# Will this change to a Trainium2 kernel pass its check?

The kernel runs 4 model parts in a row (deberta, vae, musicgen, opt350) on the 8 cores of one Trainium2 chip. It is written with Tile and Bass and kept as a source tree under src/, which a build step joins into one file. The check builds it, runs it in the instruction-level simulator with the race detector on, and compares the outputs with a reference. The source before the change passes.

## The change

~~~diff
--- a/src/deberta/attention.py
+++ b/src/deberta/attention.py
@@ -1,6 +1,7 @@
 from concourse import mybir
 from src.common.gemm import backwards
 from src.deberta.config import HEADS, TOKENS
+from src.deberta.qkv import keep_values, value_pairs
 ALU, ACT = mybir.AluOpType, mybir.ActivationFunctionType
 LOWEST = -3.0e38
 UNITS = 5 * HEADS
@@ -50,6 +51,8 @@
     def turn(self, u):
         if u < UNITS:
             self.pe.after(self.act, self.at["exp"][u])
+        if u == 0:
+            self.pe.after(self.act, max(self.at.pop(("v", 6)), self.at.pop(("v", 7))))
         if u > 0:
             self.pe.after(self.dve, max(self.at["keep_a"].get(u - 1, 0), self.at["send"].get(u - 4, 0)))
         if u < UNITS:
@@ -71,6 +74,14 @@
         self.pe.after(self.dve, self.at["out"][u])
         ps = self.arena.bank_bf(6)[p0:128, 512:640]
         self.at["turn_out"][u] = self.pe.up(self.nc.tensor.transpose(ps, self.d.mix[:, i, c0:c0 + 128 - p0], self.k.consts.eye[:]))
+    def values(self, i, bank):
+        ps = self.arena.bank(bank)[:, 0:384]
+        if ("v", bank) in self.at:
+            self.pe.after(self.act, self.at["v", bank])
+        for out, lhsT, rhs, start, stop in value_pairs(self.d, i, ps):
+            mm = self.nc.tensor.matmul(out, lhsT, rhs, start=start, stop=stop)
+        self.act.after(self.pe, self.pe.up(mm))
+        self.at["v", bank] = self.act.up(keep_values(self.nc.scalar.copy, self.d, i, ps))
     def keep_a(self, u):
         self.dve.after(self.pe, self.at["turn_out"].get(u - 3, self.at["turn_a"][u]))
         if u > 1:
@@ -113,6 +124,11 @@
         live = lambda back: 0 <= n - back < UNITS
         if live(-1):
             self.score(n + 1)
+        if n == 0:
+            self.values(4, 6)
+            self.values(6, 7)
+        if n == 1:
+            self.values(8, 6)
         if live(0):
             self.top(n)
             self.negate(n)
@@ -139,7 +155,8 @@
         s.dve.last(d.mixA, d.mix, d.b, *d.s, *d.pT, *d.win, d.small, psum)
         s.act.last(*d.s, *d.p, *d.pT, d.small, psum)
         s.pool.last(d.small)
-        s.pe.last(*d.qT, *d.kT, *d.p, *d.pT, d.v, d.mix, k.consts.eye, psum)
+        s.pe.last(*d.qT, *d.kT, *d.p, *d.pT, d.v, d.mix, d.xT, d.w_qkv[2], k.consts.eye, psum)
+        s.act.last(d.v)
     send_early()
     with k.sections.open("d_attend_end") as s:
         a.enter(s)
--- a/src/deberta/qkv.py
+++ b/src/deberta/qkv.py
@@ -4,6 +4,13 @@
 from src.deberta.config import DIM, KB, QUERIES, TOKENS
 ALU, ACT = mybir.AluOpType, mybir.ActivationFunctionType
 CHUNKS = ((0, 512), (512, 1024), (1024, 1280))
+def value_pairs(d, i, ps):
+    for j in range(2):
+        for a in range(KB):
+            lhsT = d.xT[:, a, 128 * (i + j):128 * (i + j) + 128]
+            yield ps[:, 192 * j:192 * j + 192], lhsT, d.w_qkv[2][:, a, :], a == 0, a == KB - 1
+def keep_values(copy, d, i, ps):
+    return copy(d.v[:, i:i + 2, :], ps.rearrange("p (n c) -> p n c", c=192))
 class Project:
     def __init__(self, k, d, s):
         self.k, self.d, self.s, self.nc = k, d, s, k.nc
@@ -52,14 +59,8 @@
             d.kT[half][0:rows, c0:c1], ps[0:rows], ACT.Identity, bias=d.b[0:rows, 3 * half + 1:3 * half + 2])
         self.group(c1 - c0, needs, pairs, keep, self.act)
     def values(self, i):
-        d, heads = self.d, lambda t: t.rearrange("p (n c) -> p n c", c=192)
-        def pairs(ps):
-            for j in range(2):
-                for a in range(KB):
-                    lhsT = d.xT[:, a, 128 * (i + j):128 * (i + j) + 128]
-                    yield heads(ps)[:, j, :], lhsT, d.w_qkv[2][:, a, :], a == 0, a == KB - 1
-        keep = lambda ps: self.nc.vector.tensor_copy(d.v[:, i:i + 2, :], heads(ps))
-        self.group(384, [self.kept[i], self.kept[i + 1]], pairs, keep, self.dve)
+        keep = lambda ps: keep_values(self.nc.vector.tensor_copy, self.d, i, ps)
+        self.group(384, [self.kept[i], self.kept[i + 1]], lambda ps: value_pairs(self.d, i, ps), keep, self.dve)
     def queries(self, half, c0, c1, needs):
         d, rows = self.d, 128 - 64 * half
         w = d.w_qkv[0][:, :, 128 * half:128 * half + rows]
@@ -88,9 +89,7 @@
         p.turn(6)
         p.keys(1, 0)
         p.turn(7)
-        p.values(4)
         p.turn(8)
-        p.values(6)
         p.turn(9)
         p.keys(0, 1)
         for steps, n in (p.kept[i] for i in (7, 9)):
@@ -98,7 +97,6 @@
         p.dve.after(p.dve)
         picked = p.pick()
         p.keys(1, 1)
-        p.values(8)
         p.keys(0, 2)
         p.keys(1, 2)
         for half in range(2):
--- a/src/opt350/attention.py
+++ b/src/opt350/attention.py
@@ -3,11 +3,12 @@
 from src.common.gemm import accumulate
 from src.opt350.config import B, KB, PAST, SCALE
 ALU, ACT = mybir.AluOpType, mybir.ActivationFunctionType
+def clear(k, o):
+    k.nc.gpsimd.memset(o.q_diag[:], 0.0)
+    k.nc.gpsimd.memset(o.ones[:], 1.0)
 def turn_keys(k, o):
     nc = k.nc
     with k.sections.open("o_keys") as s:
-        s.pool.up(nc.gpsimd.memset(o.q_diag[:], 0.0))
-        s.pool.up(nc.gpsimd.memset(o.ones[:], 1.0))
         for j in range(3):
             ps = k.arena.bank_bf(3 + j).rearrange("p (i l t) -> p i l t", i=4, l=2)
             for i in range(4):
@@ -17,7 +18,6 @@
                         mm = nc.tensor.transpose(ps[64 * h:64 * h + 64, i, l, :], block, k.consts.eye[:])
             s.act.after(s.pe, s.pe.up(mm))
             s.act.up(nc.scalar.copy(o.kT[:, 4 * j:4 * j + 4], ps))
-        s.pool.last(o.q_diag, o.ones)
         s.pe.last(o.k_past, k.consts.eye, k.arena.psum)
         s.act.last(o.kT, k.arena.psum)
 def project(k, s, o):
--- a/src/opt350/layer.py
+++ b/src/opt350/layer.py
@@ -1,14 +1,15 @@
 from src.common.exchange import Exchange
 from src.opt350 import tail
-def load(k, o):
-    for n, t in (("k", o.k_past), ("v", o.v_past)):
-        source = k.ins[f"opt350_{n}_past"][:, :, :, :].rearrange("(g i) h (n l) e -> g n i h (l e)", g=2, l=2)
-        k.stream.load(t, *((t[64 * g:64 * g + 64], source[g]) for g in range(2)))
-    k.stream.load(o.w["o"], (o.w["o"][:], k.ins["opt350_w_o"][:, :]))
-    for n in ("q", "k", "v", "up"):
-        k.stream.rows(o.w[n], k.ins["opt350_w_" + n][:, :])
-def load_down(k, o):
-    k.stream.rows(o.w["down"], k.ins["opt350_w_down"][:, :])
+def load(k, o, *names):
+    for n in names:
+        if n in ("k_past", "v_past"):
+            t = getattr(o, n)
+            source = k.ins["opt350_" + n][:, :, :, :].rearrange("(g i) h (n l) e -> g n i h (l e)", g=2, l=2)
+            k.stream.load(t, *((t[64 * g:64 * g + 64], source[g]) for g in range(2)))
+        elif n == "o":
+            k.stream.load(o.w["o"], (o.w["o"][:], k.ins["opt350_w_o"][:, :]))
+        else:
+            k.stream.rows(o.w[n], k.ins["opt350_w_" + n][:, :])
 def run(k, o, prepare_ride, ride):
     flat = [part[:].rearrange("p a t -> p (a t)") for part in o.part]
     with Exchange(k, [o.got[0][:], o.got[1][:], ride[0]], 3) as x:
--- a/src/schedule.py
+++ b/src/schedule.py
@@ -42,10 +42,27 @@
     return Params(k, layer, vectors, PARAMS + 512 * slot, k.side)
 def between(k, m, o):
     musicgen.load(k, m, "down")
-    opt350.load(k, o)
+    opt350.load(k, o, "k_past")
     k.consts.cast()
     for p in (k.vp, k.mp, k.op):
         p.turn(7)
+def beside_vae(k, d, e, m, o):
+    def first():
+        ffn.turn_back(k, d)
+        k.stream.hold(e.norms[0].got[:])
+        opt350.load(k, o, "v_past")
+    def second():
+        embed.keys_of_memory(k, m)
+        k.stream.hold(e.norms[1].got[:])
+        opt350.load(k, o, "q", "k", "v", "o")
+    def third():
+        opt_attention.turn_keys(k, o)
+        k.stream.hold(e.norms[2].got[:])
+        opt350.load(k, o, "up")
+    def fourth():
+        opt_attention.clear(k, o)
+        opt350.load(k, o, "down")
+    return first, second, third, fourth
 def run(tc, ins, outs):
     with ExitStack() as stack:
         stack.enter_context(tc.manual_schedule())
@@ -73,10 +90,7 @@
         k.mp = params(k, "m", "musicgen_", MUSICGEN_VECTORS, 2)
         k.op = params(k, "o", "opt350_", OPT_VECTORS, 3)
         deberta.feed_forward(k, d, lambda: musicgen.load(k, m, "mem", "co", "up"), lambda: between(k, m, o))
-        vae.run(k, e, d.y0T, lambda: ffn.turn_back(k, d))
-        opt350.load_down(k, o)
-        embed.keys_of_memory(k, m)
-        opt_attention.turn_keys(k, o)
+        vae.run(k, e, d.y0T, beside_vae(k, d, e, m, o))
         only = dict(cond=nc.sync.partition_id() == 0)
         stores = [lambda: deberta.store_output(k, d, only), lambda: vae_attention.store_output(k, e, only)]
         musicgen.run(k, m, e.rows, o.xT, [vae_attention.home(e), deberta.home(d)], stores)
--- a/src/vae/attention.py
+++ b/src/vae/attention.py
@@ -29,7 +29,7 @@
 def keys(k, v):
     nc, g, psum = k.nc, v.norms[2], k.arena.psum
     with k.sections.open("v_keys") as s:
-        keep_warm(k, 6, 18)
+        keep_warm(k, 6, 4)
         done = groupnorm.combine(k, s, v, 2, k.vp.span("g_at", KB), k.vp.span("b_at", KB))
         keep_warm(k, 6, 8)
         ready = []
--- a/src/vae/conv.py
+++ b/src/vae/conv.py
@@ -28,7 +28,7 @@
     gain, bias = (k.vp.span(name + "_r" + str(n + 1), KB) for name in ("g", "b"))
     with k.sections.open(f"v_conv{n}") as s:
         pe, act, dve = s.pe, s.act, s.dve
-        keep_warm(k, 6, 18)
+        keep_warm(k, 6, 18 if n == 0 else 6)
         done = groupnorm.combine(k, s, v, n, gain, bias)
         edges.pick(k, s, v, g)
         act.after(dve, done)
--- a/src/vae/layer.py
+++ b/src/vae/layer.py
@@ -9,18 +9,20 @@
             k.stream.load(w, (w[:], k.ins["vae_w_" + n][:, :, :].rearrange("j (a p) c -> p j a c", p=128)))
         else:
             k.stream.rows(v.w[n], k.ins["vae_w_" + n][:, :])
-def run(k, v, y0T, beside_first):
+def run(k, v, y0T, beside):
     got = [g.got for g in v.norms]
     with Exchange(k, [got[0][:], got[1][:], got[2][:], v.got_k[:], v.got_v[:], v.rows[:]], 6) as x:
         conv.prepare(k, v)
         conv.first_stats(k, v, y0T)
         x.gather(0, got[0][:], v.norms[0].pay[:])
         tables.load(k, tables.SILU)
-        beside_first()
+        beside[0]()
         conv.first(k, v, y0T)
         x.gather(1, got[1][:], v.norms[1].pay[:])
+        beside[1]()
         conv.second(k, v, y0T)
         x.gather(2, got[2][:, :, 0:STATS], v.norms[2].pay[:, 0:STATS])
+        beside[2]()
         attention.keys(k, v)
         x.gather(3, v.got_k[:].rearrange("p r b t -> p r (b t)"), v.kT[:].rearrange("p b t -> p (b t)"), hold=True)
         attention.values(k, v)
@@ -28,4 +30,5 @@
         attention.queries(k, v)
         attention.attend(k, v)
         x.hand_over(5, v.rows[:], v.odd[:])
+        beside[3]()
 
~~~

## Review

The change moves three value projections of DeBERTa into attention, and spreads OPT loads over the VAE phase. Which order and guards does src/schedule.py set for loads, holds and sections?

~~~text
$ cat -n src/schedule.py | sed -n '1,80p'
1	from contextlib import ExitStack
2	from src.common import tables
3	from src.common.arena import Arena
4	from src.common.consts import Consts
5	from src.common.map import PARAMS
6	from src.common.params import Params
7	from src.common.section import Sections
8	from src.common.stream import Stream
9	from src.deberta import ffn
10	from src.deberta import layer as deberta
11	from src.deberta import load as deberta_load
12	from src.deberta.config import VECTORS as DEBERTA_VECTORS
13	from src.deberta.plan import Plan as DebertaPlan
14	from src.musicgen import embed, mlp
15	from src.musicgen import layer as musicgen
16	from src.musicgen.config import VECTORS as MUSICGEN_VECTORS
17	from src.musicgen.plan import Plan as MusicgenPlan
18	from src.opt350 import attention as opt_attention
19	from src.opt350 import layer as opt350
20	from src.opt350.config import VECTORS as OPT_VECTORS
21	from src.opt350.plan import Plan as OptPlan
22	from src.vae import attention as vae_attention
23	from src.vae import edges
24	from src.vae import layer as vae
25	from src.vae.config import VECTORS as VAE_VECTORS
26	from src.vae.plan import Plan as VaePlan
27	class Kernel:
28	    def __init__(self, tc, ins, outs, stack):
29	        self.tc, self.nc, self.ins, self.outs = tc, tc.nc, ins, outs
30	        self.arena = Arena(tc, stack)
31	        self.consts = Consts(self.nc, self.arena, 0)
32	        self.sections = Sections(tc, self.nc)
33	        self.stream = Stream(tc, self.nc.sync, "stream", 8)
34	        self.start = Stream(tc, self.nc.scalar, "start", 2)
35	        self.side = Stream(tc, self.nc.gpsimd, "side", 4)
36	    def read_index(self):
37	        self.parity_v = self.nc.vector.partition_id() % 2
38	        self.rank_g = self.nc.gpsimd.partition_id()
39	        self.parity_g = self.rank_g % 2
40	def params(k, layer, prefix, names, slot):
41	    vectors = [(n, k.ins[prefix + n] if n != "time" else k.ins[prefix + n][0, :]) for n in names]
42	    return Params(k, layer, vectors, PARAMS + 512 * slot, k.side)
43	def between(k, m, o):
44	    musicgen.load(k, m, "down")
45	    opt350.load(k, o)
46	    k.consts.cast()
47	    for p in (k.vp, k.mp, k.op):
48	        p.turn(7)
49	def run(tc, ins, outs):
50	    with ExitStack() as stack:
51	        stack.enter_context(tc.manual_schedule())
52	        k = Kernel(tc, ins, outs, stack)
53	        nc = k.nc
54	        d, e, m, o = DebertaPlan(k.arena), VaePlan(k.arena), MusicgenPlan(k.arena), OptPlan(k.arena)
55	        k.read_index()
56	        k.consts.load_eye(k.start)
57	        deberta_load.first(k, d)
58	        tables.load(k, tables.LN_EXP)
59	        nc.gpsimd.keepalive_nop([nc.gpsimd.lower_ap(d.x[3][:])])
60	        deberta_load.second(k, d)
61	        k.stream.hold(d.win[2][:])
62	        deberta_load.third(k, d)
63	        k.dp = params(k, "d", "deberta_", DEBERTA_VECTORS, 0)
64	        vae.load(k, e, "c1", "c2")
65	        deberta.project_and_mix(k, d)
66	        k.stream.hold(d.gotB[64:128])
67	        vae.load(k, e, *"kvqo")
68	        musicgen.load(k, m, "ck", "cv", "q", "k", "v", "o", "cq")
69	        k.dp.turn(7)
70	        edges.load(k, e)
71	        k.consts.load_rest(k.side)
72	        k.vp = params(k, "v", "vae_", VAE_VECTORS, 1)
73	        k.mp = params(k, "m", "musicgen_", MUSICGEN_VECTORS, 2)
74	        k.op = params(k, "o", "opt350_", OPT_VECTORS, 3)
75	        deberta.feed_forward(k, d, lambda: musicgen.load(k, m, "mem", "co", "up"), lambda: between(k, m, o))
76	        vae.run(k, e, d.y0T, lambda: ffn.turn_back(k, d))
77	        opt350.load_down(k, o)
78	        embed.keys_of_memory(k, m)
79	        opt_attention.turn_keys(k, o)
80	        only = dict(cond=nc.sync.partition_id() == 0)
~~~

Which PSUM banks do score and turn use in DeBERTa attention?

~~~text
$ cat -n src/deberta/attention.py | sed -n '1,80p'
1	from concourse import mybir
2	from src.common.gemm import backwards
3	from src.deberta.config import HEADS, TOKENS
4	ALU, ACT = mybir.AluOpType, mybir.ActivationFunctionType
5	LOWEST = -3.0e38
6	UNITS = 5 * HEADS
7	EARLY = 3
8	STEPS = ("score", "top", "neg", "exp", "turn_a", "turn_b", "keep_a", "keep_b", "mix", "out", "turn_out", "send")
9	class Attention:
10	    def __init__(self, k, d):
11	        self.k, self.d, self.nc, self.arena = k, d, k.nc, k.arena
12	        self.at = {name: {} for name in STEPS}
13	    def enter(self, s):
14	        self.pe, self.act, self.dve, self.pool = s.pe, s.act, s.dve, s.pool
15	        self.at = {name: dict.fromkeys(steps, 0) for name, steps in self.at.items()}
16	    def scores(self, u):
17	        return self.arena.bank(3 * (u % 2), 3)
18	    def score(self, u):
19	        h, i = divmod(u, 5)
20	        p0 = 64 * (h % 2)
21	        qT, kT = self.d.qT[h // 2][p0:p0 + 64, 128 * i:128 * i + 128], self.d.kT[h // 2][p0:p0 + 64, :]
22	        if u > 1:
23	            self.pe.after(self.dve, self.at["top"][u - 2])
24	        if u > 5:
25	            self.pe.after(self.dve, self.at["out"][u - 6])
26	        for c0, c1 in ((0, 512), (512, 1024), (1024, 1280)):
27	            mm = self.nc.tensor.matmul(self.scores(u)[:, c0:c1], qT, kT[:, c0:c1], start=True, stop=True)
28	        self.at["score"][u] = self.pe.up(mm)
29	    def top(self, u):
30	        d, (h, i) = self.d, divmod(u, 5)
31	        self.dve.after(self.pe, self.at["mix"][u - 4] if u > 3 else self.at["score"][u])
32	        if u > 1:
33	            self.dve.after(self.act, self.at["exp"][u - 2])
34	        win = d.win[h][:, 1024 - 256 * i:1024 - 256 * i + TOKENS]
35	        self.at["top"][u] = self.dve.up(self.nc.vector.tensor_tensor_reduce(
36	            d.s[u % 2][:], self.scores(u)[:, 0:TOKENS], win, 1.0, LOWEST, ALU.add, ALU.max, d.small[:, u, 0:1]))
37	    def negate(self, u):
38	        small = self.d.small
39	        self.pool.after(self.dve, self.at["top"][u])
40	        self.at["neg"][u] = self.pool.up(self.nc.gpsimd.tensor_scalar(small[:, u, 1:2], small[:, u, 0:1], -1.0, None, ALU.mult))
41	    def exp(self, u):
42	        d = self.d
43	        self.act.after(self.pool, self.at["neg"][u])
44	        if u > 1:
45	            self.act.after(self.pe, self.at["turn_b"][u - 2])
46	        self.at["exp"][u] = self.act.up(self.nc.scalar.activation(
47	            d.p[u % 2][:], d.s[u % 2][:], ACT.Exp, bias=d.small[:, u, 1:2], accum_out=d.small[:, u, 2:3]))
48	    def turned(self, bank, n):
49	        return self.arena.bank_bf(bank)[:, 0:128 * n].rearrange("p (a t) -> p a t", t=128)
50	    def turn(self, u):
51	        if u < UNITS:
52	            self.pe.after(self.act, self.at["exp"][u])
53	        if u > 0:
54	            self.pe.after(self.dve, max(self.at["keep_a"].get(u - 1, 0), self.at["send"].get(u - 4, 0)))
55	        if u < UNITS:
56	            self.turn_blocks(u, "turn_a", self.turned(6, EARLY), 0)
57	        if u >= 8:
58	            self.turn_out(u - 3)
59	        if u < UNITS:
60	            if u > 0:
61	                self.pe.after(self.act, self.at["keep_b"][u - 1])
62	            self.turn_blocks(u, "turn_b", self.turned(7, 10 - EARLY), EARLY)
63	    def turn_blocks(self, u, name, ps, first):
64	        for r in range(ps.shape[1]):
65	            block = self.d.p[u % 2][:, 128 * (first + r):128 * (first + r) + 128]
66	            mm = self.nc.tensor.transpose(ps[:, r, :], block, self.k.consts.eye[:])
67	        self.at[name][u] = self.pe.up(mm)
68	    def turn_out(self, u):
69	        h, i = divmod(u, 5)
70	        c0, p0 = (0, 0) if h == 1 else (128, 64)
71	        self.pe.after(self.dve, self.at["out"][u])
72	        ps = self.arena.bank_bf(6)[p0:128, 512:640]
73	        self.at["turn_out"][u] = self.pe.up(self.nc.tensor.transpose(ps, self.d.mix[:, i, c0:c0 + 128 - p0], self.k.consts.eye[:]))
74	    def keep_a(self, u):
75	        self.dve.after(self.pe, self.at["turn_out"].get(u - 3, self.at["turn_a"][u]))
76	        if u > 1:
77	            self.dve.after(self.pe, self.at["mix"][u - 2])
78	        self.at["keep_a"][u] = self.dve.up(self.nc.vector.tensor_copy(self.d.pT[u % 2][:, 0:EARLY, :], self.turned(6, EARLY)))
79	    def keep_b(self, u):
80	        self.act.after(self.pe, self.at["turn_b"][u])
~~~

Which steps does the main loop run per index n, and which tensors does the end of the section release?

~~~text
$ cat -n src/deberta/attention.py | sed -n '80,150p'
80	        self.act.after(self.pe, self.at["turn_b"][u])
81	        if u > 1:
82	            self.act.after(self.pe, self.at["mix"][u - 2])
83	        self.at["keep_b"][u] = self.act.up(self.nc.scalar.copy(self.d.pT[u % 2][:, EARLY:10, :], self.turned(7, 10 - EARLY)))
84	    def mix(self, u):
85	        d, h = self.d, u // 5
86	        self.pe.after(self.dve, self.at["keep_a"][u])
87	        self.pe.after(self.act, self.at["keep_b"][u])
88	        if u > 3:
89	            self.pe.after(self.dve, self.at["out"][u - 4])
90	        for r in range(10):
91	            mm = self.nc.tensor.matmul(self.mixed(u), d.pT[u % 2][:, r, :], d.v[:, r, 64 * h:64 * h + 64], start=r == 0, stop=r == 9)
92	        self.at["mix"][u] = self.pe.up(mm)
93	    def mixed(self, u):
94	        return self.scores(u)[:, TOKENS:TOKENS + 64]
95	    def out(self, u):
96	        d, (h, i) = self.d, divmod(u, 5)
97	        inv = d.small[:, u, 3:4]
98	        self.dve.after(self.act, self.at["exp"][u])
99	        self.dve.up(self.nc.vector.reciprocal(inv, d.small[:, u, 2:3]))
100	        self.dve.after(self.pe, self.at["mix"][u])
101	        self.dve.after(self.dve)
102	        self.at["out"][u] = self.dve.up(self.nc.vector.tensor_scalar(d.mix[:, i, 64 * h:64 * h + 64], self.mixed(u), inv, None, ALU.mult))
103	    def send(self, u):
104	        h, i = divmod(u, 5)
105	        rows = slice(0, 128) if h == 1 else slice(64, 128)
106	        ps = backwards(self.arena.bank_bf(6)[rows, 512:640])
107	        to = (self.d.mixA if h == 1 else self.d.mixB)[rows]
108	        to, q = (to[:, :, 0:16], 16) if i == 0 else (to[:, 2 * i - 2:2 * i, 16:80], 64)
109	        self.dve.after(self.pe, self.at["turn_out"][u])
110	        bias = self.d.b[rows, 2:3] if h == 1 else self.d.b[rows, 5:6]
111	        self.at["send"][u] = self.dve.up(self.nc.vector.tensor_scalar(to, ps.rearrange("p (s q) -> p s q", q=q), bias, None, ALU.add))
112	    def tick(self, n):
113	        live = lambda back: 0 <= n - back < UNITS
114	        if live(-1):
115	            self.score(n + 1)
116	        if live(0):
117	            self.top(n)
118	            self.negate(n)
119	        if live(1):
120	            self.exp(n - 1)
121	        if n >= 2:
122	            self.turn(n - 2)
123	        if live(4):
124	            self.out(n - 4)
125	        if live(2):
126	            self.keep_a(n - 2)
127	            self.keep_b(n - 2)
128	        if live(5) and n >= 10:
129	            self.send(n - 5)
130	        if live(3):
131	            self.mix(n - 3)
132	def attend(k, d, send_early):
133	    a, psum = Attention(k, d), k.arena.psum
134	    with k.sections.open("d_attend") as s:
135	        a.enter(s)
136	        a.score(0)
137	        for n in range(UNITS):
138	            a.tick(n)
139	        s.dve.last(d.mixA, d.mix, d.b, *d.s, *d.pT, *d.win, d.small, psum)
140	        s.act.last(*d.s, *d.p, *d.pT, d.small, psum)
141	        s.pool.last(d.small)
142	        s.pe.last(*d.qT, *d.kT, *d.p, *d.pT, d.v, d.mix, k.consts.eye, psum)
143	    send_early()
144	    with k.sections.open("d_attend_end") as s:
145	        a.enter(s)
146	        for n in range(UNITS, UNITS + 5):
147	            a.tick(n)
148	        s.dve.last(d.mixB, d.mix, d.b, *d.pT, d.small, psum)
149	        s.act.last(d.s[0], d.p[0], *d.pT, d.small, psum)
150	        s.pe.last(*d.p, *d.pT, d.v, d.mix, k.consts.eye, psum)
~~~

The diff puts values at ticks 0 and 1 ahead of turn(0), and its pops empty both keys before enter runs again. Hazards: d.xT and d.w_qkv[2] kept alive longer, count orders, late memsets. Where does the DeBERTa plan place its tiles?

~~~text
$ cat -n src/deberta/plan.py | sed -n '1,54p'
1	from src.common.arena import BF, F32
2	from src.common.map import DEBERTA_DOWN, DEBERTA_TOKENS, DEBERTA_UP, VAE_WORK
3	from src.deberta.config import HALF, HB, KB, MINE, QUERIES, TOKENS, WINDOW
4	class Plan:
5	    def __init__(self, arena):
6	        at = arena.place
7	        self.w_up = [at(f"d_w_up{i}", [128, KB, 768], BF, DEBERTA_UP + 9_216 * i) for i in range(4)]
8	        self.w_down = [at(f"d_w_down{i}", [128, 6, KB * 128], BF, DEBERTA_DOWN + 9_216 * i) for i in range(4)]
9	        o = DEBERTA_TOKENS
10	        self.xT = at("d_xT", [128, KB, TOKENS], BF, o)
11	        self.x = [at(f"d_x{i}", [128, 2, KB * 128], BF, o + 15_360 + 3_072 * i) for i in range(5)]
12	        self.s = [at(f"d_s{i}", [128, TOKENS], F32, o + 15_360 + 5_120 * i) for i in range(2)]
13	        self.p = [at(f"d_p{i}", [128, TOKENS], BF, o + 25_600 + 2_560 * i) for i in range(2)]
14	        o += 30_720
15	        self.w_qkv = [at(f"d_w_{n}", [128, KB, 192], BF, o + 2_304 * i) for i, n in enumerate("qkv")]
16	        o += 6_912
17	        self.kT = [at(f"d_kT{i}", [128, TOKENS], BF, o + 2_560 * i) for i in range(2)]
18	        o += 5_120
19	        self.qT = [at(f"d_qT{i}", [128, QUERIES], BF, o + 1_280 * i) for i in range(2)]
20	        self.v = at("d_v", [128, TOKENS // 128, 192], BF, o + 2_560)
21	        self.mix = at("d_mix", [128, 5, 192], BF, o + 6_400)
22	        o += 8_320
23	        self.win = [at(f"d_win{h}", [128, WINDOW], BF, o + 4_608 * h) for h in range(3)]
24	        o += 13_824
25	        self.pT = [at(f"d_pT{i}", [128, 10, 128], BF, o + 2_560 * i) for i in range(2)]
26	        self.xqT = at("d_xqT", [128, KB, QUERIES], BF, o)
27	        o += 7_680
28	        self.mixA = at("d_mixA", [128, 8, HALF], BF, o)
29	        self.mixB = at("d_mixB", [128, 8, HALF], BF, o + 1_280)
30	        self.gotA = at("d_gotA", [128, 8, HALF], BF, o + 2_560)
31	        self.gotB = at("d_gotB", [128, 8, HALF], BF, o + 3_840)
32	        o += 5_120
33	        self.small = at("d_small", [128, 15, 4], F32, o)
34	        self.b_rows = at("d_b_rows", [3, 192], BF, o + 256)
35	        self.b = at("d_b", [128, 6], F32, o + 640)
36	        o += 672
37	        self.w_oA = at("d_w_oA", [128, 4, KB * 128], BF, o)
38	        self.w_oB = at("d_w_oB", [128, 2, KB * 128], BF, o + 6_144)
39	        o += 9_216
40	        self.xoT = at("d_xoT", [128, KB, MINE], BF, o)
41	        self.end = o + 1_920
42	        o = DEBERTA_TOKENS
43	        self.z = at("d_z", [128, KB, MINE], F32, o)
44	        self.work = at("d_work", [128, KB, MINE], F32, o + 3_840)
45	        self.x1 = at("d_x1", [128, KB, MINE], F32, o + 7_680)
46	        self.x1b = at("d_x1b", [128, KB, MINE], BF, o + 13_440)
47	        o += 15_360
48	        self.sq = at("d_sq", [128, KB, MINE], BF, o + 10_240)
49	        self.zb = at("d_zb", [128, KB, MINE], BF, o + 12_160)
50	        self.hid = at("d_hid", [128, HB, MINE], BF, o)
51	        self.stat = at("d_stat", [128, MINE], F32, o + 7_680)
52	        self.y0T = at("d_y0T", [128, KB, MINE], BF, o + 8_320)
53	        self.y0 = at("d_y0", [HALF, 2, KB * 128], BF, o)
54	        self.home = at("d_home", [HALF, 8, 2, KB * 128], BF, VAE_WORK)
~~~

The map of bytes decides what shares d.xT, d.w_qkv and the OPT weights. What are the addresses?

~~~text
$ grep -rnE . src/common/map.py
1:PARAMS = 5_376
2:EDGES = 7_424
3:VAE_WEIGHTS = 7_936
4:MUSICGEN_WORK = VAE_WEIGHTS
5:OPT_WORK = 33_408
6:DEBERTA_UP = VAE_WEIGHTS + 40_960
7:OPT_WEIGHTS = DEBERTA_UP
8:MUSICGEN_DOWN = OPT_WEIGHTS + 16_384
9:DEBERTA_DOWN = DEBERTA_UP + 36_864
10:VAE_WORK = DEBERTA_DOWN
11:DEBERTA_TOKENS = DEBERTA_DOWN + 36_864
12:OPT_DOWN = DEBERTA_TOKENS
13:OPT_TURNED = DEBERTA_TOKENS + 8_192
14:HOME_1 = DEBERTA_TOKENS + 18_432
15:DEBERTA_HEADS = DEBERTA_TOKENS + 30_720
16:MUSICGEN_WEIGHTS = DEBERTA_HEADS
~~~

The OPT plan decides what each late load and each late memset overwrites. Where does each OPT tile lie?

~~~text
$ grep -rnE . src/opt350/plan.py
1:from src.common.arena import BF, F32
2:from src.common.map import OPT_DOWN, OPT_TURNED, OPT_WEIGHTS, OPT_WORK
3:from src.opt350.config import B, DIM, HB, HID, KB, PAST
4:class Plan:
5:    def __init__(self, arena):
6:        at, o = arena.place, OPT_WEIGHTS
7:        self.w = {n: at(f"o_w_{n}", [128, KB, 128], BF, o + 2_048 * i) for i, n in enumerate("qkv")}
8:        self.w["o"] = at("o_w_o", [128, DIM], BF, o + 6_144)
9:        self.w["up"] = at("o_w_up", [128, KB, HID], BF, o + 8_192)
10:        self.w["down"] = at("o_w_down", [128, HB, DIM], BF, OPT_DOWN)
11:        self.k_past = at("o_k_past", [128, B // 2, 2, 128], BF, o + 24_576)
12:        self.v_past = at("o_v_past", [128, B // 2, 2, 128], BF, o + 30_720)
13:        self.kT = at("o_kT", [128, B // 2, 2, 128], BF, OPT_TURNED)
14:        o = OPT_WORK
15:        self.xT = at("o_xT", [128, KB, B], BF, o)
16:        self.q = at("o_q", [128, B], F32, o + 384)
17:        self.k = at("o_k", [128, B], F32, o + 480)
18:        self.v = at("o_v", [128, B], F32, o + 576)
19:        self.q_two = at("o_q_two", [128, B, 2], F32, o + 672)
20:        self.qk = at("o_qk", [128, B, 2], F32, o + 864)
21:        self.q_diag = at("o_q_diag", [128, B, 2 * B], BF, o + 1_056)
22:        o += 3_360
23:        self.p = at("o_p", [2 * B, PAST + 1], F32, o)
24:        self.p16 = at("o_p16", [2 * B, PAST], BF, o + 544)
25:        self.pT = at("o_pT", [128, 2, 2 * B], BF, o + 1_216 + 6_912)
26:        self.new = at("o_new", [2 * B, B], F32, o + 896)
27:        self.small = at("o_small", [128, 4], F32, o + 992)
28:        self.ones = at("o_ones", [128, 1], F32, o + 1_024)
29:        self.vnew = at("o_vnew", [128, B], F32, o + 1_056)
30:        self.mix = at("o_mix", [128, B], BF, o + 1_152)
31:        self.part = [at(f"o_part{i}", [128, KB, B], BF, o + 1_216 + 384 * i) for i in range(2)]
32:        self.got = [at(f"o_got{i}", [128, 8, KB * B], BF, o + 1_984 + 3_072 * i) for i in range(2)]
33:        o += 8_320
34:        self.z = at("o_z", [128, KB, B], F32, o)
35:        self.work = at("o_work", [128, KB, B], F32, o + 768)
36:        self.x1 = at("o_x1", [128, KB, B], F32, o + 1_536)
37:        self.sq = at("o_sq", [128, KB, B], BF, o + 2_304)
38:        self.zb = at("o_zb", [128, KB, B], BF, OPT_WORK + 2_400)
39:        self.x1b = at("o_x1b", [128, KB, B], BF, o + 2_688)
40:        self.stat = at("o_stat", [128, B], F32, o + 3_072)
(42 lines in all)
~~~

The VAE plan decides which VAE tiles share bytes with OPT tiles. Where does each VAE tile lie?

~~~text
$ grep -rnE . src/vae/plan.py
1:from src.common.arena import BF, F32
2:from src.common.map import EDGES, HOME_1, VAE_WEIGHTS, VAE_WORK
3:from src.vae.config import DIM, KB, MINE, PAY, RUN
4:class Norm:
5:    def __init__(self, at, n, o):
6:        self.pay = at(f"v_pay{n}", [128, PAY], F32, o)
7:        self.got = at(f"v_got{n}", [128, 8, PAY], F32, o + 128)
8:        self.sums = at(f"v_sums{n}", [128, 2 * KB], F32, o + 896)
9:        self.mean = at(f"v_mean{n}", [128, 2, KB], F32, o + 928)
10:        self.t = at(f"v_t{n}", [128, 3, KB], F32, o + 960)
11:        self.a = at(f"v_a{n}", [128, KB], F32, o + 1_024)
12:        self.b = at(f"v_b{n}", [128, KB], F32, o + 1_056)
13:class Plan:
14:    def __init__(self, arena):
15:        at, o = arena.place, VAE_WEIGHTS
16:        self.w_c = [at(f"v_w_c{i}", [128, 3, KB, DIM], BF, o + 12_288 * i) for i in range(2)]
17:        o += 24_576
18:        self.w = {n: at(f"v_w_{n}", [128, KB, DIM], BF, o + 4_096 * i) for i, n in enumerate("qkvo")}
19:        o = VAE_WORK
20:        self.got_k = at("v_got_k", [128, 8, KB, MINE], BF, o)
21:        self.got_v = at("v_got_v", [128, 8, DIM], BF, o + 8_192)
22:        o += 16_384
23:        self.norms = [Norm(at, n, o + 1_088 * n) for n in range(3)]
24:        o += 3_264
25:        self.h = at("v_h", [128, KB, 2, RUN + 2], BF, o)
26:        self.y = at("v_y", [128, KB, MINE], F32, o + 1_056)
27:        self.x1 = at("v_x1", [128, KB, MINE], F32, o + 3_104)
28:        o += 5_152
29:        self.edge = at("v_edge", [128, 4, 32], F32, EDGES)
30:        self.picked = at("v_picked", [128, KB, 4, 32], F32, o)
31:        self.ends = at("v_ends", [128, KB, 4], F32, o + 2_048)
32:        self.valid = at("v_valid", [128, 4], F32, o + 2_112)
33:        self.b_time = at("v_b_time", [128, KB], F32, o + 2_144)
34:        self.top = at("v_top", [128, 4], F32, o + 2_176)
35:        self.q = at("v_q", [128, KB, MINE], BF, o)
36:        self.h3 = at("v_h3", [128, KB, MINE], BF, o + 1_024)
37:        o += 2_208
38:        self.kT = at("v_kT", [128, KB, MINE], BF, o)
39:        self.v = at("v_v", [128, DIM], BF, o + 1_024)
40:        self.junk = at("v_junk", [128, 2, KB, MINE], BF, o + 2_048)
(48 lines in all)
~~~

The plans put OPT q_diag and ones over the VAE weights and OPT keys over DeBERTa tokens. Which tiles of MusicGen lie over the OPT weights, the OPT key tile or the bytes of q_diag?

~~~text
$ cat -n src/musicgen/plan.py | sed -n '1,43p'
1	from src.common.arena import BF, F32
2	from src.common.map import MUSICGEN_DOWN, MUSICGEN_WEIGHTS, MUSICGEN_WORK
3	from src.musicgen.config import DIM, HB, HID, KB, MB, MEM, T, TAIL
4	class Plan:
5	    def __init__(self, arena):
6	        at, o = arena.place, MUSICGEN_WEIGHTS
7	        self.w = {n: at(f"m_w_{n}", [128, KB, 128], BF, o + 2_048 * i) for i, n in enumerate(("q", "k", "v", "cq"))}
8	        o += 8_192
9	        self.w |= {n: at(f"m_w_{n}", [128, MB, 128], BF, o + 1_536 * i) for i, n in enumerate(("ck", "cv"))}
10	        o += 3_072
11	        self.w |= {n: at(f"m_w_{n}", [128, KB, DIM], BF, o + 16_384 * i) for i, n in enumerate(("o", "co"))}
12	        o += 32_768
13	        self.w["up"] = at("m_w_up", [128, KB, HID], BF, o)
14	        self.mem = at("m_mem", [128, MEM], BF, o + 8_192)
15	        self.memT = at("m_memT", [128, MB, T], BF, o + 9_728)
16	        self.ckT = at("m_ckT", [128, T], BF, o + 11_264)
17	        self.cv = at("m_cv", [128, 128], BF, o + 11_520)
18	        self.w["down"] = at("m_w_down", [128, HB, DIM], BF, MUSICGEN_DOWN)
19	        o = MUSICGEN_WORK
20	        self.x = at("m_x", [T, DIM], F32, o)
21	        self.xn = at("m_xn", [T, DIM], BF, o + 4_096)
22	        self.hT = at("m_hT", [128, KB, T], BF, o + 6_144)
23	        o += 8_192
24	        self.qT = at("m_qT", [128, T], BF, o)
25	        self.kT = at("m_kT", [128, T], BF, o + 256)
26	        self.v = at("m_v", [128, 128], BF, o + 512)
27	        self.s = at("m_s", [T, 2, T], F32, o + 768)
28	        self.p = at("m_p", [T, 2, T], BF, o + 1_792)
29	        self.pT = at("m_pT", [T, 2, T], BF, o + 2_304)
30	        self.mix = [at(f"m_mix{i}", [128, T], BF, o + 2_816 + 256 * i) for i in range(2)]
31	        self.got = [at(f"m_got{i}", [128, 8, T], BF, o + 3_328 + 2_048 * i) for i in range(2)]
32	        self.small = at("m_small", [128, 24], F32, o + 7_424)
33	        self.soft = at("m_soft", [128, 4, 2], F32, o + 7_520)
34	        o += 7_552
35	        self.hid = at("m_hid", [128, HB, T], BF, o)
36	        self.part = at("m_part", [T, DIM], BF, o + 1_024)
37	        self.tail = at("m_tail", [128, KB, TAIL], BF, o + 3_072)
38	        self.got_tail = at("m_got_tail", [128, 8, KB * TAIL], BF, o + 3_456)
39	        self.xT_tail = at("m_xT_tail", [128, KB, TAIL], F32, o + 6_528)
40	        o += 7_296
41	        self.got_rows = at("m_got_rows", [128, DIM], BF, o)
42	        self.y2_mine = at("m_y2_mine", [16, DIM], BF, MUSICGEN_WORK + 6_144)
43	        self.y2 = at("m_y2", [128, DIM], BF, MUSICGEN_WORK + 4_096)
~~~

The pages on Tile may state what sections wait for. What do the pages say on keepalive, tile_critical and done?

~~~text
$ grep -rnE 'keepalive|tile_critical|done=|uninit|unwritten|shared_outs|wait_inc' docs
(library or docs, not printed)
~~~

Lines 116 to 180 of docs/trainium-docs/programming-models/02-tile.md hold rules on sections, one of them on tensors left out of done. What do the rules require of a tensor that the body writes or reads?

~~~text
$ cat -n docs/trainium-docs/programming-models/02-tile.md | sed -n '116,172p'
(library or docs, not printed)
~~~

The new lists name d.xT, d.w_qkv[2] and d.v. Which VAE attention tiles, banks and weights do keys and queries touch and release ahead of the late memsets?

~~~text
$ cat -n src/vae/attention.py | sed -n '1,80p'
1	from concourse import mybir
2	from src.common.warm import keep_warm
3	from src.vae import groupnorm
4	from src.vae.config import KB, MINE, SCALE
5	ALU, ACT = mybir.AluOpType, mybir.ActivationFunctionType
6	def block(m):
7	    return slice(128 * m, 128 * m + 128)
8	def spread_out(k, s, w, h, ready, banks):
9	    for a in range(KB):
10	        if ready:
11	            s.pe.after(*ready[a])
12	        for m in range(KB):
13	            mm = k.nc.tensor.matmul(k.arena.bank(banks[m])[:, 0:MINE], w[:, a, block(m)], h[:, a, :], start=a == 0, stop=a == KB - 1)
14	            if a == KB - 1:
15	                s.pe.up(mm)
16	    return [s.pe.n - KB + 1 + m for m in range(KB)]
17	def keep_biased(k, s, out, banks, bias, at):
18	    steps = []
19	    for m in range(KB):
20	        ps, b = k.arena.bank(banks[m])[:, 0:MINE], k.vp.col(bias, m)
21	        e = s.act if m % 2 == 0 else s.dve
22	        e.after(s.pe, at[m])
23	        if m % 2 == 0:
24	            e.up(k.nc.scalar.activation(out[:, m, :], ps, ACT.Identity, bias=b))
25	        else:
26	            e.up(k.nc.vector.tensor_scalar(out[:, m, :], ps, b, None, ALU.add))
27	        steps.append((e, e.n))
28	    return steps
29	def keys(k, v):
30	    nc, g, psum = k.nc, v.norms[2], k.arena.psum
31	    with k.sections.open("v_keys") as s:
32	        keep_warm(k, 6, 18)
33	        done = groupnorm.combine(k, s, v, 2, k.vp.span("g_at", KB), k.vp.span("b_at", KB))
34	        keep_warm(k, 6, 8)
35	        ready = []
36	        for b in range(KB):
37	            a, c = g.a[:, b:b + 1], g.b[:, b:b + 1]
38	            e = s.act if b % 2 == 0 else s.dve
39	            e.after(s.dve, done)
40	            if b % 2 == 0:
41	                e.up(nc.scalar.activation(v.h3[:, b, :], v.x1[:, b, :], ACT.Identity, bias=c, scale=a))
42	            else:
43	                e.up(nc.vector.tensor_scalar(v.h3[:, b, :], v.x1[:, b, :], a, c, ALU.mult, ALU.add))
44	            ready.append((e, e.n))
45	        at = spread_out(k, s, v.w["k"], v.h3, ready, range(KB))
46	        keep_biased(k, s, v.kT, range(KB), "b_k", at)
47	        s.pe.last(v.w["k"], v.h3, g.sums, k.consts.all32, k.consts.eye, psum)
48	        s.act.last(v.x1, v.h3, g.a, g.b, v.kT, k.vp.cols, psum)
49	        groupnorm.combined(s, g, v.x1, v.h3, v.kT, k.vp.cols, psum)
50	def values(k, v):
51	    nc = k.nc
52	    with k.sections.open("v_values") as s:
53	        for a in range(KB):
54	            mm = nc.tensor.matmul(k.arena.bank(4), v.h3[:, a, :], v.w["v"][:, a, :], start=a == 0, stop=a == KB - 1)
55	        s.act.after(s.pe, s.pe.up(mm))
56	        s.act.up(nc.scalar.copy(v.v[:, 0:256], k.arena.bank(4)[:, 0:256]))
57	        s.act.up(nc.scalar.copy(v.v[:, 256:512], k.arena.bank(4)[:, 256:512]))
58	        s.pe.last(v.h3, v.w["v"], k.arena.psum)
59	        s.act.last(v.v, k.arena.psum)
60	def queries(k, v):
61	    with k.sections.open("v_queries") as s:
62	        at = spread_out(k, s, v.w["q"], v.h3, None, range(KB))
63	        keep_biased(k, s, v.q, range(KB), "b_q", at)
64	        s.pe.up(keep_warm(k, 7, 16))
65	        s.pe.last(v.h3, v.w["q"], k.consts.eye, k.arena.psum)
66	        for e in (s.act, s.dve):
67	            e.last(v.q, k.vp.cols, k.arena.psum)
68	def attend(k, v):
69	    nc, bank, psum = k.nc, k.arena.bank, k.arena.psum
70	    with k.sections.open("v_attend") as s:
71	        pe, act, dve = s.pe, s.act, s.dve
72	        top, neg, total, inv = (v.top[:, j:j + 1] for j in range(4))
73	        for n, t in ((0, top), (1, inv)):
74	            out = bank(5 + n).rearrange("p (r t) -> p r t", t=MINE)
75	            for c in range(KB):
76	                mm = nc.tensor.matmul(out, v.q[:, c, :], v.got_k[:, 4 * n:4 * n + 4, c, :], start=c == 0, stop=c == KB - 1)
77	            dve.after(pe, pe.up(mm))
78	            dve.up(nc.vector.tensor_reduce(t, bank(5 + n), mybir.AxisListType.X, ALU.max))
79	        keep_warm(k, 0, 16)
80	        dve.after(dve)
~~~

The VAE attention lines show the release lists of v_keys, v_values and v_queries, but not those of v_attend, and they show keep_warm counts. Which engines, banks, weights and activation functions does keys_of_memory use, now that it stands between the two convolutions?

~~~text
$ grep -rnE . src/musicgen/embed.py
1:from src.common.gemm import accumulate
2:from src.musicgen.config import MB, T
3:def keys_of_memory(k, m):
4:    nc = k.nc
5:    with k.sections.open("m_memory") as s:
6:        ps = k.arena.bank_bf(1)[:, 0:MB * T].rearrange("p (a t) -> p a t", t=T)
7:        for a in range(MB):
8:            mm = nc.tensor.transpose(ps[:, a, :], m.mem[:, 128 * a:128 * a + 128], k.consts.eye[:])
9:        s.dve.after(s.pe, s.pe.up(mm))
10:        s.pe.after(s.dve, s.dve.up(nc.vector.tensor_copy(m.memT[:], ps)))
11:        out = k.arena.bank(2)
12:        accumulate(nc, out[:, 0:T], [(m.w["ck"][:, a, :], m.memT[:, a, :]) for a in range(MB)])
13:        s.dve.after(s.pe, s.pe.up(accumulate(nc, out[:, 128:256], [(m.memT[:, a, :], m.w["cv"][:, a, :]) for a in range(MB)])))
14:        s.dve.up(nc.vector.tensor_copy(m.ckT[:], out[:, 0:T]))
15:        s.dve.up(nc.vector.tensor_copy(m.cv[:], out[:, 128:256]))
16:        s.pe.last(m.mem, m.memT, m.w["ck"], m.w["cv"], k.consts.eye, k.arena.psum)
17:        s.dve.last(m.memT, m.ckT, m.cv, k.arena.psum)
~~~

Gather 2 fills got[2][:, :, 0:STATS], while the new hold names the whole norms[2].got tile. Does the changed kernel pass the check?

## Verdict

1. The change moves values(4), (6) and (8) into d_attend, spreads OPT loads behind holds, moves keys_of_memory and turn_keys between VAE steps, and leaves the OPT memsets outside a section.
2. Banks 6 and 7: the third group waits for the first ACT copy at bank 6. turn(0), at tick 2, waits for both banks' copies before its transposes and before mix(0) reads d.v. Score(2), the third group and exp(0) form no cycle. Both pops precede the second enter.
3. d.xT ends where d.x and d.s begin (plan.py 10-12). d.w_qkv[2] shares bytes with MusicGen weights, loaded after the gotB hold; the PE list now names both, the ACT list d.v.
4. m_memory uses banks 1 and 2, o_keys 3 to 5, and both list psum.
5. q_diag and ones overlap v_w_q and v_w_k. v_keys and v_queries list these for PE.
6. The heaviest risk is open: the hold on all of got[2], while gather 2 fills STATS columns. The kernel likely passes.

Forecast: passes.

## The check

~~~text
tile_stack_deberta_vae_musicgen_opt350.py: 41 modules, 1861 lines
Relative error of output 0 in the simulator: 2.821e-03
Relative error of output 1 in the simulator: 3.690e-03
Relative error of output 2 in the simulator: 4.603e-03
Relative error of output 3 in the simulator: 8.626e-03
1 passed
~~~

## What the pass rests on

The kernel passed, so the hold on all of got[2] did no harm in that run. The exp count in turn(0) already follows all three copies on ACT, so the wait in values is taken instead. Does the third value group race with the first copy once this wait is gone?

In Attention.values the PE waits for the ACT copy of the earlier group before the next group goes into the same bank. Group 8 follows group 4 into bank 6. Without the wait, what stands between them on the PE is group 6 in bank 7 and score(2), which waits for top(0) on DVE, and top(0) waits for score(0), not for ACT. Nothing then orders the matmuls of group 8 after ACT's read of bank 6, so the race detector should report a data race between PE and ACT on that PSUM bank.

~~~diff
--- a/src/deberta/attention.py
+++ b/src/deberta/attention.py
@@ -76,8 +76,6 @@
         self.at["turn_out"][u] = self.pe.up(self.nc.tensor.transpose(ps, self.d.mix[:, i, c0:c0 + 128 - p0], self.k.consts.eye[:]))
     def values(self, i, bank):
         ps = self.arena.bank(bank)[:, 0:384]
-        if ("v", bank) in self.at:
-            self.pe.after(self.act, self.at["v", bank])
         for out, lhsT, rhs, start, stop in value_pairs(self.d, i, ps):
             mm = self.nc.tensor.matmul(out, lhsT, rhs, start=start, stop=stop)
         self.act.after(self.pe, self.pe.up(mm))
~~~

The build should go through, and the simulated run should stop with RaceCondition on PSUM bank 6, between a PE matmul of group 8 and the ACT copy of group 4, in section d_attend.

~~~text
tile_stack_deberta_vae_musicgen_opt350.py: 41 modules, 1859 lines
E   concourse.bass_interp.WorkerRaceCondition: Worker process crashed during simulation: 1 (exit code 1), 2 (exit code 1), 3 (exit code 1), 4 (exit code 1), 5 (exit code 1), 6 (exit code 1), 7 (exit code 1), 8 (exit code 1)
E   Worker 1 raised bass_rust.PsumBankConflict: PSUM bank conflict (core 0): PE WRITE(psum) and the earlier Activation READ(psum) both use PSUM bank 6, partitions 0-31, and nothing orders them: the earlier instruction is Activation instruction #16 and engine PE is only synchronized with Activation instructions through #15. Two engines may not access one 2048-byte PSUM bank within the same 32-partition quadrant at the same time, reads included and whether or not their bytes overlap (here partitions 0-127 on Activation and 0-127 on PE): the bank is one single-ported RAM per partition and the hardware does not arbitrate. On trn2 the NEFF runs to completion and NRT reports TRAINIUM_NC_ERROR_TYPE_PSUM_COLLISION (NRT_EXEC_COMPLETED_WITH_ERR, code 1004), a colliding read can return corrupted data and a colliding Activation or DVE write is mostly dropped; measured for every pairing of a PE write, an Activation read or write and a DVE read or write in one block, clean across quadrants and across banks. Order the two with a semaphore wait, or put them on different banks. (neuron-cc's scheduler
E   Prior Instruction I-670 : ACT TensorCopy wait:S[DVE_88]>=2 out=[dt.bfloat16@timed_kernel/d_v_126_set+768:[[1920, 128], [1, 384]]] in=[dt.float32@psum_set+3072:[[4096, 128], [1, 384]]]  update:S[step_scalar_1]++1 layer=timed_kernel
E   Current Instruction I-693 :  PE Matmult out=[dt.float32@psum_set+3072:[[4096, 128], [1, 192]]] in=[dt.bfloat16@timed_kernel/d_w_v_121_set:[[1152, 128], [1, 192]], dt.bfloat16@timed_kernel/d_xT_109_set+1024:[[7680, 128], [1, 128]]] start_tensor_calc=True stop_tensor_calc=False tile_size=(128, 128) tile_position=(0, 0)  layer=timed_kernel
E   Prior READ AP: PhysicalAccessPattern(ap=[[4096, 128], [1, 384]], offset=3072, dtype=dt.float32, dynamic_ap_info=None, memref='psum', memsetref='psum_set', shape_register=None, bass_ap=None)
E   Current WRITE AP: PhysicalAccessPattern(ap=[[4096, 128], [1, 192]], offset=3072, dtype=dt.float32, dynamic_ap_info=None, memref='psum', memsetref='psum_set', shape_register=None, bass_ap=None)
E   Prior Instruction Traceback:
E     File "test_sim_stack_deberta_vae_musicgen_opt350.py", line 1161, in test_tile_stack_deberta_vae_musicgen_opt350
E       _rtest()
E     File "test_sim_stack_deberta_vae_musicgen_opt350.py", line 867, in test_tile_stack_deberta_vae_musicgen_opt350
E       _ret = tile_stack_deberta_vae_musicgen_opt350_kernel(tc, ins, outs)
E     File "src/main.py:8, in tile_stack_deberta_vae_musicgen_opt350_kernel
E       schedule__run(tc, ins, outs)
E     File "src/schedule.py:82, in schedule__run
E       deberta_layer__project_and_mix(k, d)
E     File "src/deberta/layer.py:6, in deberta_layer__project_and_mix
E       deberta_layer__mix_and_swap(k, d)
E     File "src/deberta/layer.py:18, in deberta_layer__mix_and_swap
E       deberta_attention__attend(k, d, send)
E     File "src/deberta/attention.py:152, in deberta_attention__attend
E       a.tick(n)
E     File "src/deberta/attention.py:126, in tick
E       self.values(4, 6)
E     File "src/deberta/attention.py:82, in values
E       self.at["v", bank] = self.act.up(deberta_qkv__keep_values(self.nc.scalar.copy, self.d, i, ps))
E     File "src/deberta/qkv.py:13, in deberta_qkv__keep_values
E       return copy(d.v[:, i:i + 2, :], ps.rearrange("p (n c) -> p n c", c=192))
E   Current Instruction Traceback:
E     File "test_sim_stack_deberta_vae_musicgen_opt350.py", line 1161, in test_tile_stack_deberta_vae_musicgen_opt350
E       _rtest()
E     File "test_sim_stack_deberta_vae_musicgen_opt350.py", line 867, in test_tile_stack_deberta_vae_musicgen_opt350
E       _ret = tile_stack_deberta_vae_musicgen_opt350_kernel(tc, ins, outs)
E     File "src/main.py:8, in tile_stack_deberta_vae_musicgen_opt350_kernel
E       schedule__run(tc, ins, outs)
E     File "src/schedule.py:82, in schedule__run
E       deberta_layer__project_and_mix(k, d)
E     File "src/deberta/layer.py:6, in deberta_layer__project_and_mix
E       deberta_layer__mix_and_swap(k, d)
E     File "src/deberta/layer.py:18, in deberta_layer__mix_and_swap
E       deberta_attention__attend(k, d, send)
...
E       self.values(8, 6)
E     File "src/deberta/attention.py:80, in values
E       mm = self.nc.tensor.matmul(out, lhsT, rhs, start=start, stop=stop)
E   (The other workers' errors are in this exception's `raised`, and on stderr.)
1 failed
~~~

## Why

In src/deberta/attention.py, `Attention.values` puts groups 4 and 8 into PSUM bank 6, and before group 8's matmuls PE waits for the count of ACT's copy of group 4. With that wait the changed kernel passed. With only the wait and its condition removed, worker 1 raised PsumBankConflict (the forecast had named RaceCondition): nothing ordered PE's write to bank 6 after ACT's read, instruction #16, since PE was synchronized with ACT only through #15. The runs do not isolate the moved OPT loads, the holds or the late memsets.

Where a second value group reused a PSUM bank within d_attend, the version in which PE waited for the copy of the first group passed, and the version without that wait failed.

Read before the verdict: src/schedule.py:1-80, src/deberta/attention.py:1-80, src/deberta/attention.py:80-150, src/deberta/plan.py:1-54, src/musicgen/plan.py:1-43, docs/trainium-docs/programming-models/02-tile.md:116-172, src/vae/attention.py:1-80.
